# Will this change to a Trainium2 kernel pass its check?

The kernel runs 3 model parts in a row (pythia, phi, minicpm) on the 8 cores of one Trainium2 chip. It is written with Tile and Bass and kept as a source tree under src/, which a build step joins into one file. The check builds it, runs it in the instruction-level simulator with the race detector on, and compares the outputs with a reference. The source before the change passes.

## The change

~~~diff
--- a/src/main.py
+++ b/src/main.py
@@ -22,7 +22,7 @@
     "phi.sum1 minicpm.att0",
     "minicpm.att1 phi.end1 phi.store0",
     "minicpm.att2",
-    "minicpm.values phi.store1 minicpm.mix minicpm.x2",
+    "minicpm.values minicpm.mix minicpm.x2 phi.store1",
     "minicpm.ffn minicpm.output phi.closed",
 )
 def input_shard_spec():
--- a/src/minicpm/attention.py
+++ b/src/minicpm/attention.py
@@ -79,8 +79,8 @@
         out = k.ctxt[:, n, 2 * pair : 2 * pair + 2, :]
         k.mul("v", out, context_bank(k, pair)[:, n], k.rsb[pair][:])
 def att0(k):
+    receive_queries(k, k.wait("queries", k.qe[:].rearrange("p n i m -> p (n i m)")))
     new_latent(k)
-    receive_queries(k, k.wait("queries", k.qe[:].rearrange("p n i m -> p (n i m)")))
     rope_scores(k, 0)
     new_latent_norm(k)
     rot_evacuations(k, 1, "aa")
@@ -101,19 +101,19 @@
         maximum(k, 1, g)
     negated_max(k, 1)
 def att2(k):
-    for groups in ((0, 1), (2, 3)):
+    for groups, engines in (((0, 1), "aa"), ((2, 3), "vv")):
         weight_transposes(k, 0, groups)
-        weight_evacuations(k, 0, groups, "vv")
+        weight_evacuations(k, 0, groups, engines)
+        for s in range(2):
+            context(k, 0, s, groups)
     softmax_sums(k, 0)
     for g in range(4):
         pair_exponentials(k, 1, g)
     new_exponential(k, 1)
-    for groups in ((0, 1), (2, 3)):
-        for s in range(2):
-            context(k, 0, s, groups)
     new_context(k, 0)
     spread_reciprocals(k, 0)
     weight_transposes(k, 1, (0, 1))
+    k.wait("weights")
     weight_evacuations(k, 1, (0, 1), "vv")
     normalize_context(k, 0)
     context(k, 1, 0, (0, 1))
--- a/src/minicpm/cache.py
+++ b/src/minicpm/cache.py
@@ -56,7 +56,7 @@
 def new_latent_norm(k):
     for pair in range(2):
         k.dve.tensor_reduce(k.ssq[:, pair : pair + 1], _new_rows(k, pair)[:, C + ROT :], AX.X, ALU.add)
-    inverse_rms(k, k.rst[:], k.ssq[:], C, EPS)
+    inverse_rms(k, k.rst[:], k.ssq[:], C, EPS, by_exp=True)
     for pair in range(2):
         latent, factor = _new_rows(k, pair)[:, 0:C], k.rst[:, pair : pair + 1]
         k.dve.scalar_tensor_tensor(k.nlat[:, pair, 0:C], latent, factor, k.gcb[:], ALU.mult, ALU.mult)
--- a/src/minicpm/config.py
+++ b/src/minicpm/config.py
@@ -29,7 +29,7 @@
 ROW_SIN = ROW_COS + 32
 ROW_END = ROW_SIN + 32
 WARM = {
-    "queries": 2, "before the mix": 8, "mix": 6,
+    "queries": 3, "weights": 1, "before the mix": 8, "mix": 6,
     "x2": 9, "activation": 4, "hid": 1, "shares": 6,
 }
 SHARDS = shards(
--- a/src/minicpm/loads.py
+++ b/src/minicpm/loads.py
@@ -44,7 +44,7 @@
 def down_ends(k):
     rest = load(k.wdr, (k.wdr[:], k.ins["w_down"][KT_F * P :, :]))
     tiles = k.ins["w_down"][0 : KT_F * P, :].rearrange("(p t) n -> p t n", p=P)
-    return [rest, *one_each(k.wdl, lambda n: tiles[:, KT_F - 1, D // 2 * n : D // 2 * n + D // 2])]
+    return [*w_down(k, [0]), rest, *one_each(k.wdl, lambda n: tiles[:, KT_F - 1, D // 2 * n : D // 2 * n + D // 2])]
 def down_late(k):
-    return w_down(k, range(len(DOWN)))
+    return w_down(k, range(1, len(DOWN)))
 
--- a/src/minicpm/plan.py
+++ b/src/minicpm/plan.py
@@ -94,7 +94,7 @@
 BANKS = {
     "whole": (0, 1, 2, 3, 4, 5, 6, 7),
     "wait": {
-        "queries": 0, "before the mix": 5,
+        "queries": 0, "weights": 2, "before the mix": 5,
         "mix": 2, "x2": 0, "activation": 2,
         "hid": 2, "shares": 0,
     },
~~~

## Review

Nothing is printed yet apart from the change. The first question is how src/main.py orders the stages of the models, and which stages stand around minicpm.values, phi.store1 and minicpm.x2.

~~~text
$ cat -n src/main.py | sed -n '1,80p'
1	from src.common.program import run, shards_of
2	from src.minicpm.layer import MiniCPM
3	from src.phi.layer import Phi
4	from src.pythia.layer import Pythia
5	LAYERS = (Pythia, Phi, MiniCPM)
6	TIMELINE = (
7	    "pythia.head",
8	    "pythia.two",
9	    "pythia.up",
10	    "pythia.rest phi.fetch",
11	    "phi.hand pythia.down",
12	    "phi.stats0 pythia.second",
13	    "pythia.third phi.turn0 phi.stats1",
14	    "phi.totals pythia.sixth pythia.fifth",
15	    "phi.turn1 phi.qkv0 minicpm.meet",
16	    "phi.qkv1 pythia.end",
17	    "phi.up minicpm.early phi.open phi.up_more",
18	    "minicpm.fetch minicpm.hand pythia.store_last phi.down0",
19	    "minicpm.more minicpm.ready phi.down1 phi.out0 phi.sum0 minicpm.arrived phi.down1_end",
20	    "minicpm.gate minicpm.squares minicpm.start minicpm.rms minicpm.project",
21	    "minicpm.keys phi.end0",
22	    "phi.sum1 minicpm.att0",
23	    "minicpm.att1 phi.end1 phi.store0",
24	    "minicpm.att2",
25	    "minicpm.values phi.store1 minicpm.mix minicpm.x2",
26	    "minicpm.ffn minicpm.output phi.closed",
27	)
28	def input_shard_spec():
29	    return shards_of(LAYERS)
30	def tile_stack_pythia_phi_minicpm_b_kernel(tc, ins, outs):
31	    run(tc, LAYERS, TIMELINE, ins, outs)
~~~

Line 25 of src/main.py holds minicpm.values, phi.store1, minicpm.mix and minicpm.x2, so the change moves phi.store1 behind minicpm.x2. The next question is which banks the helpers of src/minicpm/attention.py use.

~~~text
$ cat -n src/minicpm/attention.py | sed -n '1,80p'
1	from src.common.base import ALU, CORES, F32, P
2	from src.common.order import free_of
3	from src.common.pe import GROUPS, turn
4	from src.common.softmax import exponentials, negated_max_of, row_max, total_and_inverse
5	from src.minicpm.cache import (
6	    new_context, new_exponential, new_latent, new_latent_columns, new_latent_norm, new_scores, rot_evacuations,
7	)
8	from src.minicpm.config import B, C, H, HL, ROW, SCALE
9	def receive_queries(k, warm):
10	    regions = [k.whole16("received", n)[:, 0 : HL * B] for n in range(3)]
11	    rope, *lat = [region.rearrange("p (h r i) -> p h r i", h=HL, r=CORES) for region in regions]
12	    flat = lambda out: out.rearrange("p r i -> p (r i)")
13	    pairs = [
14	        (flat(rope[rows, h]), k.qrecv[:, ROW * h + C : ROW * h + ROW]) for rows in GROUPS for h in range(HL)
15	    ]
16	    pairs += [
17	        (flat(lat[n][:, h]), k.qrecv[:, ROW * h + P * n : ROW * h + P * n + P]) for n in range(2) for h in range(HL)
18	    ]
19	    turn(k, pairs, k.ident[0:B, 0:B])
20	    for letter, dst, src in (("a", k.qr[:], rope), ("v", k.qe[:, 0], lat[0]), ("a", k.qe[:, 1], lat[1])):
21	        dst = dst[:, :, 0:H].rearrange("p i (h r) -> p i h r", r=CORES)
22	        inst = k.copy(letter, dst, src.rearrange("p h r i -> p i h r"))
23	        free_of(k.tc, inst, warm, "PE runs it ahead of the transposes copied here")
24	def scores_bank(k, pair, g):
25	    return k.whole("scores", [pair, g])
26	def rope_scores(k, pair):
27	    for s in range(2):
28	        i = 2 * pair + s
29	        for g in ((1, 2, 3, 0), (0, 1, 2, 3))[pair]:
30	            rows = GROUPS[g]
31	            keys = k.rott[rows, 4 * i : 4 * i + 4, :].rearrange("p n s -> p (n s)")
32	            k.mm(scores_bank(k, pair, g)[64 * s : 64 * s + 64, :], k.qr[rows, i, :], keys, start=True)
33	def scores(k, pair, g):
34	    for n in range(2):
35	        for s in range(2):
36	            i = 2 * pair + s
37	            k.mm(scores_bank(k, pair, g)[64 * s : 64 * s + 64, :], k.qe[:, n, i, :], k.kt[i][:, g::4, :, n])
38	def maximum(k, pair, g):
39	    row_max(k, k.mx[pair][:, g : g + 1], scores_bank(k, pair, g))
40	def negated_max(k, pair):
41	    negated_max_of(k, k.nb[pair][:], k.mx[pair][:], k.snew[:, pair : pair + 1], SCALE, k.m4[pair][:])
42	def pair_exponentials(k, pair, g):
43	    src = scores_bank(k, pair, g).rearrange("q (b u p) -> q b p u", b=2, u=2)
44	    exponentials(k, k.pm[:, 2 * g : 2 * g + 2], src, k.nb[pair][:], SCALE, sums=k.sums[pair][:, g : g + 1])
45	def softmax_sums(k, pair):
46	    k.dve.tensor_scalar(k.dg[pair][:], k.idp[:], k.sums[pair][:, 4:5], None, ALU.mult)
47	    total_and_inverse(k, k.total[pair][:], k.rs[pair][:], k.sums[pair][:])
48	def weight_bank(k, pair, groups, s):
49	    return k.whole("weights", [(pair, groups[0]), s])
50	def weight_transposes(k, pair, groups):
51	    for g in groups:
52	        for b in (2 * g, 2 * g + 1):
53	            for s in range(2):
54	                rows, col = slice(64 * s, 64 * s + H), H * (b - 2 * groups[0])
55	                words = k.pm[rows, b].rearrange("q p u -> q (p u)").bitcast(F32)
56	                k.tr(weight_bank(k, pair, groups, s)[:, col : col + H], words, k.identf[rows, rows])
57	def weight_evacuations(k, pair, groups, engines):
58	    first, n = 2 * groups[0], 2 * len(groups)
59	    for s in range(2):
60	        dst = k.ptw[pair][:, s, first : first + n].rearrange("p b m u -> p (b m u)").bitcast(F32)
61	        k.copy(engines[s], dst, weight_bank(k, pair, groups, s)[:, 0 : n * H])
62	def context_bank(k, pair):
63	    return k.whole("context", pair)[:, 0 : 4 * H].rearrange("c (k s m) -> c k s m", k=2, s=2)
64	def context(k, pair, s, groups):
65	    ptw, i, out = k.ptw[pair], 2 * pair + s, context_bank(k, pair)
66	    for g in groups:
67	        for b in (2 * g, 2 * g + 1):
68	            for u in range(2):
69	                t = 4 * (2 * (b % 2) + u) + g
70	                for n in range(2):
71	                    start = (s, b, u, n) == (0, 0, 0, 0)
72	                    k.mm(out[:, n, s, :], k.lat[i][:, t, n::2], ptw[:, s, b, :, u], start=start)
73	def spread_reciprocals(k, pair):
74	    out = k.whole("reciprocals", pair)[:, 0:P]
75	    k.tr(out, k.rs[pair][:].to_broadcast([P, P]), k.identf[:])
76	    k.copy("v", k.rsb[pair][:], out.rearrange("c (s m) -> c s m", s=2)[:, :, 0:H])
77	def normalize_context(k, pair):
78	    for n in range(2):
79	        out = k.ctxt[:, n, 2 * pair : 2 * pair + 2, :]
80	        k.mul("v", out, context_bank(k, pair)[:, n], k.rsb[pair][:])
~~~

The question here is the order of transposes, evacuations and contexts in the rest of src/minicpm/attention.py, from att0 onward.

~~~text
$ cat -n src/minicpm/attention.py | sed -n '81,150p'
81	def att0(k):
82	    new_latent(k)
83	    receive_queries(k, k.wait("queries", k.qe[:].rearrange("p n i m -> p (n i m)")))
84	    rope_scores(k, 0)
85	    new_latent_norm(k)
86	    rot_evacuations(k, 1, "aa")
87	    for g in range(4):
88	        scores(k, 0, g)
89	        maximum(k, 0, g)
90	        if g == 1:
91	            new_latent_columns(k)
92	    new_scores(k)
93	    negated_max(k, 0)
94	def att1(k):
95	    for g in range(4):
96	        pair_exponentials(k, 0, g)
97	    new_exponential(k, 0)
98	    rope_scores(k, 1)
99	    for g in range(4):
100	        scores(k, 1, g)
101	        maximum(k, 1, g)
102	    negated_max(k, 1)
103	def att2(k):
104	    for groups in ((0, 1), (2, 3)):
105	        weight_transposes(k, 0, groups)
106	        weight_evacuations(k, 0, groups, "vv")
107	    softmax_sums(k, 0)
108	    for g in range(4):
109	        pair_exponentials(k, 1, g)
110	    new_exponential(k, 1)
111	    for groups in ((0, 1), (2, 3)):
112	        for s in range(2):
113	            context(k, 0, s, groups)
114	    new_context(k, 0)
115	    spread_reciprocals(k, 0)
116	    weight_transposes(k, 1, (0, 1))
117	    weight_evacuations(k, 1, (0, 1), "vv")
118	    normalize_context(k, 0)
119	    context(k, 1, 0, (0, 1))
120	    weight_transposes(k, 1, (2,))
121	    weight_evacuations(k, 1, (2,), "va")
122	    context(k, 1, 1, (0, 1))
123	    weight_transposes(k, 1, (3,))
124	    weight_evacuations(k, 1, (3,), "va")
125	    softmax_sums(k, 1)
126	    context(k, 1, 0, (2,))
127	    context(k, 1, 1, (2,))
128	    spread_reciprocals(k, 1)
129	    context(k, 1, 0, (3,))
130	    context(k, 1, 1, (3,))
131	    new_context(k, 1)
132	    normalize_context(k, 1)
~~~

The question here is what src/minicpm/plan.py, around the BANKS table at line 94, states about bank names.

~~~text
$ cat -n src/minicpm/plan.py | sed -n '81,160p'
81	    "part": held([P, NL], "mix ffn"),
82	    "x2s": held([B, KD, B], "mix ffn"),
83	    "h2t": held([P, KD, B], "ffn"),
84	    "sq2": held([P, KD, B], "ffn"),
85	    "sqs": held([P, B], "ffn"),
86	    "r2": held([P, 1], "ffn", F32),
87	    "gz": held([P, 224], "values ffn", F32),
88	    "hid": held([P, 224], "ffn"),
89	    "hidt": held([P, KT_F, B], "ffn"),
90	    "hidr": held([REM, B], "ffn"),
91	    "psend": held([P, CORES, NB], "ffn"),
92	    "fin": held([P, NB], "ffn"),
93	}
94	BANKS = {
95	    "whole": (0, 1, 2, 3, 4, 5, 6, 7),
96	    "wait": {
97	        "queries": 0, "before the mix": 5,
98	        "mix": 2, "x2": 0, "activation": 2,
99	        "hid": 2, "shares": 0,
100	    },
101	    "rows": 0,
102	    "w_uk": (4, 5),
103	    "x": (4, 5),
104	    "rms": 7,
105	    "new": 3,
106	    "queries": 0,
107	    "absorbed": (6, 1),
108	    "rope": 2,
109	    "keys": (0, 5),
110	    "staging": (((4, 3), (6, 1)), ((7, 2), (4, 3)), ((6, 1), (7, 2)), ((4, 3), (6, 1))),
111	    "position": (7, 4),
112	    "columns": 7,
113	    "received": (2, 6, 0),
114	    "scores": ((0, 1, 2, 3), (4, 5, 6, 7)),
115	    "weights": {(0, 0): (0, 1), (0, 2): (2, 3), (1, 0): (1, 3), (1, 2): (4, 5), (1, 3): (1, 3)},
116	    "context": (0, 2),
117	    "reciprocals": (2, 6),
118	    "heads": (0, 1, 2),
119	    "mix": (7, 0, 1, 3, 4),
120	    "w_o": (2, 6),
121	    "x2": (3, 4),
122	    "gate_up": 5,
123	    "squares": 7,
124	    "hid": (0, 1, 3, 4),
125	    "down": (2, 7, 0),
126	    "out": 6,
127	}
~~~

Hazards: context 0 shares bank 0 with weights (0, 0), and the new bank 2 wait meets reciprocals 0 and context 1. Others are inverse_rms with by_exp and new_latent order. The question is what src/minicpm/cache.py does in new_latent, new_latent_norm and the others around line 56.

~~~text
$ cat -n src/minicpm/cache.py | sed -n '1,80p'
1	from src.common import pipeline
2	from src.common.base import ALU, AX, CORES, F32, P
3	from src.common.norm import inverse_rms
4	from src.common.pe import turn
5	from src.common.softmax import exponentials
6	from src.minicpm.config import B, C, EPS, H, KV, ROT, SCALE
7	def rot_transposes(k, pair):
8	    slots = lambda n: k.rot[pair][:, 4 * n : 4 * n + 4, :].rearrange("p t r -> p (t r)")
9	    turn(k, [(k.whole16("keys", pair)[:, P * n : P * n + P], slots(n)) for n in range(8)])
10	def rot_evacuations(k, pair, engines):
11	    src = k.whole16("keys", pair).rearrange("p (u n i s) -> p u i n s", u=2, n=4, i=2)
12	    dst = k.rott[:, 8 * pair : 8 * pair + 8, :].rearrange("p (i n) (s u) -> p u i n s", i=2, u=2)
13	    return [k.copy(engines[u], dst[:, u], src[:, u]) for u in range(2)][-1]
14	def _half(half):
15	    return [4 * n + 2 * half + j for n in range(4) for j in range(2)]
16	def lat_transposes(k, i, half):
17	    for n, t in enumerate(_half(half)):
18	        words = k.lat[i][:, t, :].bitcast(F32)
19	        for g in range(2):
20	            rows, out = slice(64 * g, 64 * g + 64), k.whole("staging", [i, half, g])
21	            last = k.tr(out[:, 64 * n : 64 * n + 64], words[rows, :], k.identf[rows, rows])
22	    return last
23	def lat_evacuation(k, i, half, g, letter):
24	    words = k.kt[i][:].rearrange("w t p k -> w t (p k)").bitcast(F32)
25	    dst = words.rearrange("w (n h j) p -> w h n j p", h=2, j=2)[:, half]
26	    src = k.whole("staging", [i, half, g]).rearrange("w (n j s) -> w n j s", j=2, s=64)
27	    return k.copy(letter, dst[:, :, :, 64 * g : 64 * g + 64], src)
28	def early_latents(k, sequences):
29	    halves = [(i, half) for i in sequences for half in range(2)]
30	    def step(i, half):
31	        fill = lambda: lat_transposes(k, i, half)
32	        drain = lambda g, letter: lat_evacuation(k, i, half, g, letter)
33	        banks = [k.banks[n] for n in k.bank_number("staging", [i, half])] if (i, half) in halves[-3:] else []
34	        return fill, drain, banks + ([k.kt[i]] if half else [])
35	    whole = [*(k.lat[i] for i in sequences), k.identf]
36	    pipeline.run_halves(k, "early_latents", [step(*half) for half in halves], 3, whole)
37	def new_latent_rows(k):
38	    raw, rope, spread = k.kvrecv, KV - ROT, [B, CORES, KV]
39	    out, squares = k.dexp[:, 0 : CORES * KV].rearrange("q (r j) -> q r j", r=CORES), k.dexp[:, CORES * KV :]
40	    k.mul("p", k.nrow[:], raw[:], k.cm[:])
41	    k.mul("p", k.nturn[:, 0:16], raw[:, rope + 16 : KV], k.sm[:, 0:16])
42	    k.mul("p", k.nturn[:, 16:32], raw[:, rope : rope + 16], k.sm[:, 16:32])
43	    k.add("p", k.nrow[:, rope:], k.nrow[:, rope:], k.nturn[:])
44	    ranks = k.ranks[:].unsqueeze(2).to_broadcast(spread)
45	    k.mul("p", out, k.nrow[:].unsqueeze(1).to_broadcast(spread), ranks)
46	    k.mul("p", k.nsq[:], raw[:], k.lm[:])
47	    k.mul("p", k.nsq[:], k.nsq[:], raw[:])
48	    k.copy("p", squares[:, 0:KV], k.nsq[:])
49	    k.pool.tensor_tensor(out=squares[:, KV:], in0=k.nsq[:], in1=squares[:, 0:KV], op=ALU.subtract)
50	def _new_rows(k, pair):
51	    return k.whole("position", pair)[:, 0 : C + ROT + 2 * KV]
52	def new_latent(k):
53	    for pair in range(2):
54	        sel = k.sel[:, 2 * pair : 2 * pair + 2, :].rearrange("q s m -> q (s m)")
55	        k.mm(_new_rows(k, pair), sel, k.dexp[:], start=True)
56	def new_latent_norm(k):
57	    for pair in range(2):
58	        k.dve.tensor_reduce(k.ssq[:, pair : pair + 1], _new_rows(k, pair)[:, C + ROT :], AX.X, ALU.add)
59	    inverse_rms(k, k.rst[:], k.ssq[:], C, EPS)
60	    for pair in range(2):
61	        latent, factor = _new_rows(k, pair)[:, 0:C], k.rst[:, pair : pair + 1]
62	        k.dve.scalar_tensor_tensor(k.nlat[:, pair, 0:C], latent, factor, k.gcb[:], ALU.mult, ALU.mult)
63	        k.copy("a", k.nlat[:, pair, C:], _new_rows(k, pair)[:, C : C + ROT])
64	def new_latent_columns(k):
65	    columns = k.whole("columns")[:, 384:396]
66	    for pair in range(2):
67	        for n, cols in enumerate((slice(0, C, 2), slice(1, C, 2), slice(C + ROT - P, C + ROT))):
68	            out = columns[:, 6 * pair + 2 * n : 6 * pair + 2 * n + 2]
69	            k.mm(out, k.nlat[:, pair, cols], k.ident[:, 0:P:64], start=pair == 0 and n == 0)
70	    k.copy("a", k.ncol[:].rearrange("p a b -> p (a b)"), columns)
71	def new_scores(k):
72	    out = k.whole("columns")
73	    for s in range(2):
74	        rows = slice(64 * s, 64 * s + 64)
75	        for pair in range(2):
76	            for n in range(2):
77	                col = k.ncol[:, pair, 2 * n + s : 2 * n + s + 1]
78	                k.mm(out[rows, pair : pair + 1], k.qe[:, n, 2 * pair + s, :], col, start=pair == 0 and n == 0)
79	    for s in range(2):
80	        rows = slice(64 * s, 64 * s + 64)
~~~

The tables of src/minicpm/plan.py put the reciprocals of pair 0 and context of pair 1 in bank 2. src/main.py imports MiniCPM from src/minicpm/layer.py. The question is what wait and whole do with a bank.

~~~text
$ cat -n src/minicpm/layer.py | sed -n '1,80p'
1	from src.common.base import BANK, BF16, CORES, D, KD, P
2	from src.common.layer import Layer
3	from src.common.stream import SHORT
4	from src.minicpm import config, plan
5	from src.minicpm.attention import att0, att1, att2
6	from src.minicpm.config import B, GATED
7	from src.minicpm.constants import double_angles
8	from src.minicpm.ffn import ffn, output
9	from src.minicpm.front import (
10	    begin, keys, project, ready, rms_of_x, second_cache, squares_of_x, x_arrived,
11	)
12	from src.minicpm.loads import early_cache, first_cache, gate_up, small, w_q
13	from src.minicpm.mix import await_x2, mix, values
14	def hand(k):
15	    k.stream.run("minicpm_queries", [*w_q(k), *small(k)], row=SHORT)
16	    double_angles(k)
17	def early(k):
18	    k.stream.run("minicpm_early_cache", early_cache(k), row=SHORT)
19	def fetch(k):
20	    k.stream.run("minicpm_first_cache", first_cache(k), row=SHORT)
21	def gate(k):
22	    before_x, to = GATED
23	    k.stream.run("minicpm_gate0", gate_up(k, range(1, before_x)))
24	    k.stream.run("minicpm_gate1", gate_up(k, range(before_x, to)), k.x_there)
25	class MiniCPM(Layer):
26	    NAME = "minicpm"
27	    TILES, BANKS, SHARDS, WARM = plan.TILES, plan.BANKS, config.SHARDS, config.WARM
28	    FLOWS = config.FLOWS
29	    STAGES = {"meet": lambda k: None, "early": early, "fetch": fetch, "hand": hand, "more": second_cache, "gate": gate}
30	    STAGES |= {"ready": ready, "arrived": x_arrived, "start": begin}
31	    STAGES |= {"squares": squares_of_x, "rms": rms_of_x, "project": project, "keys": keys}
32	    STAGES |= {"att0": att0, "att1": att1, "att2": att2, "values": values, "mix": mix, "x2": await_x2, "ffn": ffn}
33	    STAGES |= {"output": output}
34	    def start(self):
35	        self.banks = [self.bank("whole", [P, BANK], at=n) for n in range(8)]
36	        self.banks16 = [b[:].bitcast(BF16) for b in self.banks]
37	    def arrivals(self):
38	        return self.kvrecv, self.qrecv, self.inbox
39	    @property
40	    def x(self):
41	        return self.inbox[0:B, 0:D]
42	    @property
43	    def mrecv(self):
44	        return self.inbox[:, 0:640]
45	    @property
46	    def x2t(self):
47	        return self.inbox[:, 640 : 640 + KD * B].rearrange("p (t b) -> p t b", b=B)
48	    @property
49	    def precv(self):
50	        return self.inbox[:, D:].rearrange("p (s n) -> p s n", s=CORES)
51	    @property
52	    def orow(self):
53	        return self.x
54	    def whole(self, purpose, at=None):
55	        return self.banks[self.bank_number(purpose, at)][:]
56	    def whole16(self, purpose, at=None):
57	        return self.banks16[self.bank_number(purpose, at)]
58	    def wait(self, name, moving=None):
59	        return self.idle(self.whole("wait", name), name, moving)
~~~

src/minicpm/cache.py imports inverse_rms from src/common/norm.py. The question is which engines the by_exp branch uses and whether its value differs.

~~~text
$ cat -n src/common/norm.py | sed -n '1,50p'
1	from src.common.base import ACT, ALU, AX
2	def row_stats(k, out, in_):
3	    return k.dve.bn_stats(out=out, in_=in_)
4	def mean_and_variance(k, out, triples):
5	    k.dve.bn_aggr(out=out, in_=triples)
6	def two_pass_stats(k, out, in_, junk, acc):
7	    n = in_.shape[-1]
8	    k.act.activation(out=junk, in_=in_, func=ACT.Identity, accum_out=acc[:, 0:1])
9	    k.act.mul(acc[:, 1:2], acc[:, 0:1], -1.0 / n)
10	    k.act.mul(out[:, 1:2], acc[:, 0:1], 1.0 / n)
11	    k.act.activation(out=junk, in_=in_, func=ACT.Square, bias=acc[:, 1:2], accum_out=out[:, 2:3])
12	def inverse_deviation(k, out, variance, by_exp=False):
13	    if by_exp:
14	        k.act.activation(out=out, in_=variance, func=ACT.Ln, bias=k.eps[:])
15	        k.act.activation(out=out, in_=out, func=ACT.Exp, scale=-0.5)
16	    else:
17	        k.act.activation(out=out, in_=variance, func=ACT.Sqrt, bias=k.eps[:], scale=1.0)
18	        k.dve.reciprocal(out=out, in_=out)
19	def normalize_rows(k, out, in_, mean, factor):
20	    return k.dve.tensor_scalar(out=out, in0=in_, scalar1=mean, scalar2=factor, op0=ALU.subtract, op1=ALU.mult)
21	def inverse_rms(k, out, squares, width, eps, by_exp=False):
22	    n, cols = out.shape[0], out.shape[-1]
23	    k.dve.tensor_scalar(out, squares, 1.0 / width, eps, ALU.mult, ALU.add)
24	    if by_exp:
25	        k.act.activation(out=out, in_=out, func=ACT.Ln)
26	        k.act.activation(out=out, in_=out, func=ACT.Exp, scale=-0.5)
27	    else:
28	        k.pool.tensor_tensor(out, out, k.mhalf[0:n, 0:cols], ALU.pow)
29	def sum_over(k, out, in_):
30	    with k.nc.allow_low_precision("sum of squares, averaged over the model width"):
31	        k.dve.tensor_reduce(out, in_, AX.X, ALU.add)
~~~

src/minicpm/attention.py imports free_of from src/common/order.py. The question is whether free_of removes dependences and from which instructions, as it takes the warm list of the queries wait.

~~~text
$ cat -n src/common/order.py | sed -n '1,60p'
1	from concourse import mybir
2	def hold(tc, inst, after, reason):
3	    sync = mybir.DependencyInfo(mybir.DependencyClass.Sync, mybir.DependencyReason.DATA)
4	    tc.add_manual_dep(inst, after.ins.name, sync, reason=reason)
5	def free_of(tc, inst, others, reason):
6	    for other in others:
7	        tc.declare_no_dep(inst.ins, other.ins, reason=reason)
8	    return inst
~~~

The lines of src/common/order.py show that free_of hands inst.ins and each other.ins to declare_no_dep. BANKS puts position rows in banks 7 and 4. The question is which banks and engines new_scores, new_exponential and new_context use in the remaining lines of src/minicpm/cache.py.

~~~text
$ cat -n src/minicpm/cache.py | sed -n '79,140p'
79	    for s in range(2):
80	        rows = slice(64 * s, 64 * s + 64)
81	        for pair in range(2):
82	            k.mm(out[rows, pair : pair + 1], k.qr[96:P, 2 * pair + s, :], k.ncol[96:P, pair, 4 + s : 5 + s])
83	    k.copy("a", k.snew[:], out[:, 0:2])
84	def new_exponential(k, pair):
85	    exponentials(k, k.sums[pair][:, 4:5], k.snew[:, pair : pair + 1], k.nb[pair][:], SCALE)
86	def new_context(k, pair):
87	    for n in range(2):
88	        out = k.whole("context", pair)[:, 2 * H * n : 2 * H * n + 2 * H]
89	        k.mm(out, k.nlat[:, pair, n:C:2], k.dg[pair][:].rearrange("p s m -> p (s m)"))
~~~

wait in src/minicpm/layer.py calls idle, and Layer comes from src/common/layer.py. The question is which columns idle writes, its default moving operand, and what mm and copy bind.

~~~text
$ cat -n src/common/layer.py | sed -n '1,70p'
1	from src.common.arena import Scope
2	from src.common.base import ACT, ALU, F32, P
3	from src.common.constants import zeros
4	from src.common.exchange import Exchange
5	from src.common.pipeline import Handshake
6	from src.common.stream import Stream
7	class Core:
8	    def __init__(self, tc, arena):
9	        self.tc, self.nc, self.arena = tc, tc.nc, arena
10	        self.stream, self.xch, self.hands = Stream(tc), Exchange(tc, arena), Handshake(tc)
11	        self.shared = Scope(arena, "shared")
12	class Layer(Scope):
13	    def __init__(self, core, ins, out):
14	        super().__init__(core.arena, self.NAME, core.shared)
15	        self.tc, self.nc, self.ins, self.out = core.tc, core.nc, ins, out
16	        self.stream, self.xch, self.hands = core.stream, core.xch, core.hands
17	        nc = core.nc
18	        self.pe, self.act, self.dve, self.pool, self.sp = nc.tensor, nc.scalar, nc.vector, nc.gpsimd, nc.sync
19	        self.start()
20	    def start(self):
21	        pass
22	    def mm(self, out, weights, moving, start=False, stop=True):
23	        return self.pe.matmul(out, weights, moving, start=start, stop=stop, skip_group_check=True)
24	    def tr(self, out, in_, ident=None):
25	        return self.pe.transpose(out, in_, self.ident[:] if ident is None else ident)
26	    def idle(self, out, wait, moving=None):
27	        moving = zeros(self, out.shape[-1]) if moving is None else moving
28	        return [self.mm(out, zeros(self, P), moving, start=True) for _ in range(self.WARM[wait])]
29	    def engine(self, letter):
30	        return {"v": self.dve, "a": self.act, "p": self.pool}[letter]
31	    def copy(self, letter, out, in_):
32	        engine = self.engine(letter)
33	        return (engine.copy if letter == "a" else engine.tensor_copy)(out=out, in_=in_)
34	    def copy_words(self, letter, out, in_):
35	        return self.copy(letter, out.bitcast(F32), in_.bitcast(F32))
36	    def add(self, letter, out, in0, in1):
37	        return self.engine(letter).tensor_tensor(out=out, in0=in0, in1=in1, op=ALU.add)
38	    def mul(self, letter, out, in0, in1):
39	        return self.engine(letter).tensor_tensor(out=out, in0=in0, in1=in1, op=ALU.mult)
40	    def affine(self, letter, out, in_, gain, bias=None):
41	        if letter == "a":
42	            if bias is None:
43	                return self.act.mul(out, in_, gain)
44	            return self.act.activation(out=out, in_=in_, func=ACT.Identity, scale=gain, bias=bias)
45	        add = {} if bias is None else {"op1": ALU.add}
46	        return self.engine(letter).tensor_scalar(out=out, in0=in_, scalar1=gain, scalar2=bias, op0=ALU.mult, **add)
47	    def gelu(self, out, in_, bias):
48	        return self.act.activation(out=out, in_=in_, func=ACT.Gelu_apprx_tanh, bias=bias, scale=1.0)
~~~

idle in src/common/layer.py issues one matmul for each unit of WARM. The question is whether the changed kernel passes.

## Verdict

1. The change moves context 0 forward, adds a bank 2 wait, swaps receive_queries with new_latent, uses Ln and Exp, loads wd0 earlier and stores phi later.
2. Bank 0: weights (0, 0) is copied out before context 0 starts. Weights (0, 2) lies in banks 2 and 3, so no transpose clears open bank 0 before new_context adds to it.
3. The new wait writes all of bank 2. The reciprocals copy stands ahead in program order, and context 1 starts afterwards with start=True. idle drops no dependence, so Tile likely orders the write after the copy.
4. Received uses banks 2, 6 and 0, position 7 and 4. The copies' dropped waits on the wait matmuls are covered by the transposes behind them on PE, provided the scheduler keeps PE order, which was not read.
5. inverse_rms adds eps before Ln; zero rows give a finite factor. Close agreement with pow is likely.
6. Point 4 weighs most and remains open in part; it likely holds.

Forecast: passes.

## The check

~~~text
tile_stack_pythia_phi_minicpm_b.py: 48 modules, 2701 lines
Relative error of output 0 in the simulator: 4.075e-03
Relative error of output 1 in the simulator: 5.973e-03
Relative error of output 2 in the simulator: 7.516e-03
1 passed
~~~

## What the pass rests on

The check passed with relative errors of 4.075e-03, 5.973e-03 and 7.516e-03. Bank 0 holds context 0 when the weights wait runs, so its bank number is the candidate. The question is whether check.log states the error limit that a lost context must exceed.

~~~text
$ grep -rnE 'olerance|limit|Relative|rtol|error' check.log
(not printed)
~~~

In the diff normalize_context for pair 0 stands behind the weights wait. The question is where the changed src/minicpm/attention.py and src/minicpm/plan.py hold these lines now.

~~~text
$ grep -rnE '"weights"|normalize_context|k\.wait\(|context\(k, 0|new_context|spread_reciprocals' src/minicpm
src/minicpm/mix.py:59:    k.wait("before the mix")
src/minicpm/mix.py:61:    k.wait("mix")
src/minicpm/mix.py:69:    waiting = k.wait("x2")
src/minicpm/config.py:32:    "queries": 3, "weights": 1, "before the mix": 8, "mix": 6,
src/minicpm/plan.py:97:        "queries": 0, "weights": 2, "before the mix": 5,
src/minicpm/plan.py:115:    "weights": {(0, 0): (0, 1), (0, 2): (2, 3), (1, 0): (1, 3), (1, 2): (4, 5), (1, 3): (1, 3)},
src/minicpm/attention.py:6:    new_context, new_exponential, new_latent, new_latent_columns, new_latent_norm, new_scores, rot_evacuations,
src/minicpm/attention.py:49:    return k.whole("weights", [(pair, groups[0]), s])
src/minicpm/attention.py:73:def spread_reciprocals(k, pair):
src/minicpm/attention.py:77:def normalize_context(k, pair):
src/minicpm/attention.py:82:    receive_queries(k, k.wait("queries", k.qe[:].rearrange("p n i m -> p (n i m)")))
src/minicpm/attention.py:108:            context(k, 0, s, groups)
src/minicpm/attention.py:113:    new_context(k, 0)
src/minicpm/attention.py:114:    spread_reciprocals(k, 0)
src/minicpm/attention.py:116:    k.wait("weights")
src/minicpm/attention.py:118:    normalize_context(k, 0)
src/minicpm/attention.py:128:    spread_reciprocals(k, 1)
src/minicpm/attention.py:131:    new_context(k, 1)
src/minicpm/attention.py:132:    normalize_context(k, 1)
src/minicpm/ffn.py:91:    k.wait("activation")
src/minicpm/ffn.py:93:    k.wait("hid")
src/minicpm/ffn.py:96:    k.wait("shares")
src/minicpm/cache.py:86:def new_context(k, pair):
~~~

The check's output showed the three errors but no limit. The second grep showed new_context at line 113, the wait at 116 and normalize_context at 118 of src/minicpm/attention.py. The question is whether the check notices a wait matmul that writes bank 0 instead of bank 2.

BANKS["wait"]["weights"] is bank 2 in src/minicpm/plan.py, where the reciprocals are already copied out and context 1 has not started. The same wait in bank 0 falls between new_context and normalize_context of pair 0, while context 0 lies in that bank. idle multiplies zeros with start=True over the whole bank, so context 0 becomes zero and is normalized as zero. No race is expected; on each core two of the four sequences lose their attention over the context and the third output should be wrong.

~~~diff
--- a/src/minicpm/plan.py
+++ b/src/minicpm/plan.py
@@ -94,7 +94,7 @@
 BANKS = {
     "whole": (0, 1, 2, 3, 4, 5, 6, 7),
     "wait": {
-        "queries": 0, "weights": 2, "before the mix": 5,
+        "queries": 0, "weights": 0, "before the mix": 5,
         "mix": 2, "x2": 0, "activation": 2,
         "hid": 2, "shares": 0,
     },
~~~

The build and run should finish without a race or a deadlock, and output 2 should fail the comparison with wrong values, while outputs 0 and 1 likely keep their errors of 4.075e-03 and 5.973e-03.

~~~text
tile_stack_pythia_phi_minicpm_b.py: 48 modules, 2701 lines
Relative error of output 0 in the simulator: 4.075e-03
Relative error of output 1 in the simulator: 5.973e-03
Relative error of output 2 in the simulator: 1.088e-01
E   AssertionError: relative error 1.088059e-01 > 2e-2 in output 2
E   assert 0.10880594449825479 < 0.02
1 failed
~~~

## Why

In src/minicpm/plan.py the new "weights" wait names bank 2. In att2 it stands after spread_reciprocals has copied pair 0's reciprocals out of that bank and before context 1 starts there, while bank 0 keeps context 0 until normalize_context reads it. The changed kernel passed. With that wait alone moved to bank 0, idle's zeros with start=True overwrite context 0 ahead of that read: output 2 failed at 1.088e-01 against 2e-2, outputs 0 and 1 kept their errors, and no race was printed. The runs do not isolate the change's other parts, such as the earlier context 0.

Between new_context and normalize_context of pair 0 in att2, the source before the change and the passing version write no PE result to bank 0, whereas the failing version wrote the wait's zeros there.

Read before the verdict: src/main.py:1-80, src/minicpm/attention.py:1-80, src/minicpm/attention.py:81-150, src/minicpm/plan.py:81-160, src/minicpm/cache.py:1-80, src/minicpm/layer.py:1-80, src/common/norm.py:1-50, src/common/order.py:1-60, src/minicpm/cache.py:79-140, src/common/layer.py:1-70.
